# Will this change to a Trainium2 kernel pass its check?

The kernel runs 3 model parts in a row (qformer, siglip, santa) on the 8 cores of one Trainium2 chip. It is written with Tile and Bass and kept as a source tree under src/, which a build step joins into one file. The check builds it, runs it in the instruction-level simulator with the race detector on, and compares the outputs with a reference. The source before the change passes.

## The change

~~~diff
--- a/src/common/consts.py
+++ b/src/common/consts.py
@@ -14,7 +14,7 @@
         return nc.inline_tensor(np.eye(128, dtype=np.float32), name="eye"), half
     def fill(self, k, s):
         nc, pool = k.nc, s.pool
-        for view, value in ((self.ones[:], 1.0), (self.epses[:, 0:1], 1e-5), (self.epses[:, 1:2], 1e-6)):
+        for view, value in ((self.epses[:, 0:1], 1e-5), (self.epses[:, 1:2], 1e-6)):
             pool.settle()
             pool.did(nc.gpsimd.memset(view, value))
     def eps(self, value):
--- a/src/common/lines.py
+++ b/src/common/lines.py
@@ -29,7 +29,7 @@
         self.handed.add(tensor.name)
     def counted(self, sem, total, *tensors):
         self.done[(sem, total)] = [t[:] for t in tensors]
-        self.handed |= {t.name for t in tensors}
+        self.handed.update(t.name for t in tensors)
     def __enter__(self):
         self.guard = self.k.tc.tile_critical(name=self.name, done=self.done)
         self.guard.__enter__()
--- a/src/common/setup.py
+++ b/src/common/setup.py
@@ -2,25 +2,31 @@
 from src.qformer import heads
 from src.qformer import load as qformer_load
 def setup(k, p):
-    nc, c, act = k.nc, k.consts, k.nc.scalar
+    nc, c, act, sp = k.nc, k.consts, k.nc.scalar, k.nc.sync
     eye, half = c.tables(nc)
+    with Section(k, "tokens") as s:
+        act.dma_start(out=c.id32[:], in_=eye[:, :]).then_inc(k.eye_sem, 16)
+        for t, sem, (view, source) in zip(p.x_nat, k.x_sems, qformer_load.tokens(k, p)):
+            act.dma_start(out=view, in_=source).then_inc(sem, 16)
+            s.counted(sem, 16, t)
+        nc.vector.memset(k.warm.source[:], 1.0)
+        s.dve.did(nc.vector.memset(c.ones[:], 1.0))
+        nc.vector.wait_ge(k.eye_sem, 16)
+        s.dve.did(nc.vector.tensor_copy(c.ident[:], c.id32[:]))
     act.preload_act_table_set("natural_log_exp_and_others")
     with Section(k, "setup") as s:
-        act.dma_start(out=c.id32[:], in_=eye[:, :]).then_inc(k.eye_sem, 16)
         for view, source in qformer_load.first_vectors(k, k.stack):
             act.dma_start(out=view, in_=source).then_inc(k.setup_sem, 16)
-        k.act_pid = act.partition_id()
-        parts = qformer_load.own_vectors(k, p, k.stack, half)
-        for view, source in parts:
-            act.dma_start(out=view, in_=source).then_inc(k.setup_sem, 16)
-        s.counted(k.setup_sem, 16 * (len(k.stack.parts) + 1), k.stack.raw, p.row_v)
-        nc.vector.wait_ge(k.eye_sem, 16)
-        s.dve.did(nc.vector.tensor_copy(c.ident[:], c.id32[:]))
+        k.pid = sp.partition_id()
+        first, *others = qformer_load.own_vectors(k, p, k.stack, half)
+        for view, source in others:
+            sp.dma_start(out=view, in_=source).then_inc(k.setup_sem, 16)
+        s.counted(k.setup_sem, 16 * len(k.stack.parts), k.stack.raw)
         c.fill(k, s)
-        k.warm.fill(k, s)
         heads.zeros(k, s, p)
         s.pool.settle()
         s.pool.did(nc.gpsimd.memset(k.stack3.raw[:], 0.0))
+    return first
 def more_vectors(k, name, queue, sem, stack, extra=()):
     parts = [*stack.parts, *[x for _, *xs in extra for x in xs]]
     with Section(k, name) as s:
--- a/src/common/stream.py
+++ b/src/common/stream.py
@@ -12,7 +12,7 @@
             if gate is not None:
                 nc.sync.keepalive_nop([nc.sync.lower_ap(gate[:])])
             for view, source in parts:
-                nc.sync.dma_start(out=view, in_=source).then_inc(sem, 16)
+                nc.sync.dma_start(out=view, in_=source, max_dma_last_dim=self.k.dma_run).then_inc(sem, 16)
     def after(self, buffer):
         self.gate = buffer
 
--- a/src/common/warm.py
+++ b/src/common/warm.py
@@ -2,9 +2,6 @@
 class Warm:
     def __init__(self, put, dtype):
         self.source = put("warm", [128, 512], dtype)
-    def fill(self, k, s):
-        s.pool.settle()
-        return s.pool.did(k.nc.gpsimd.memset(self.source[:], 1.0))
 def warm(k, n):
     for _ in range(n):
         k.nc.tensor.matmul(k.arena.bank(BANK), lhsT=k.consts.ones[:], rhs=k.warm.source[:], start=True, stop=True)
--- a/src/qformer/inputs.py
+++ b/src/qformer/inputs.py
@@ -12,8 +12,7 @@
         line.wait(a)
         marks.append(line.did(copy(xT[:, :, slots, tokens], ps.rearrange("p j (c i) -> p j c i", c=slots.stop - slots.start))))
     return marks
-def turn_own(k, s, p, bank, free):
-    s.pe.wait(free)
+def turn_own(k, s, p, bank):
     ps, ins = turn_blocks(k, [p.x_own[:, 128 * j : 128 * j + 128] for j in range(6)], bank, 32)
     a = s.pe.did(ins)
     s.dve.wait(a)
--- a/src/qformer/layer.py
+++ b/src/qformer/layer.py
@@ -10,21 +10,20 @@
 BLOCKS = (128, 128, 128)
 def self_half(k, p):
     with Section(k, "q_self") as s:
-        warm(k, 8)
+        warm(k, 5)
         marks = inputs.turn_x(k, s, p)
         a = k.stack.turn(k, s, 6)
         for line in (s.act, s.dve, s.pool):
             line.wait(a)
         b = heads.mask_bias(k, s, p, "q_b_q", 0)
         s.act.wait(b)
-        marks = self_attention.project(k, s, p, marks)
-        fill = [lambda s: memory.turn(k, s, p, inputs.turn_own(k, s, p, 6, a))]
-        self_attention.run(k, s, p, marks, fill)
+        self_attention.run(k, s, p, self_attention.project(k, s, p, marks), lambda s: memory.turn(k, s, p, a))
     k.x.scatter("mix0", p.mix_got[0][:], p.mix_give[:])
 def first_out(k, p):
     with Section(k, "q_out0") as s:
         k.norm.meet(s, p.r, p.x_give, p.xb)
         s.pe.meet(p.w_o, 0, 1, 2)
+        own = inputs.turn_own(k, s, p, 3)
         keys = lambda b, *tiles: memory.keys(k, s, p, b, tiles)
         keys(0, 0, 1)
         ps, a = project(k, s, p.w_o, lambda c: p.mix_got[0][:, c, :], 8, 6, 0)
@@ -33,7 +32,7 @@
             memory.keys_out(k, s, p, 0, marks[-1])
             memory.keys_out(k, s, p, 1, keys(1, 0, 1, 2, 3))
         fill = [lambda s: keys(0, 2), lambda s: marks.append(keys(0, 3)), rest]
-        residual.close(k, s, p, ps, a, ("q_g_a", "q_b_a", None), fill)
+        residual.close(k, s, p, ps, (a, own), ("q_g_a", "q_b_a", None), fill)
     k.x.gather("x0", p.x_all[0][:], p.x_give[:].rearrange("p j t -> p (j t)"))
     k.x.scatter("k", p.kT[:], p.k_give[:])
 def values(k, p):
@@ -71,7 +70,7 @@
         warm(k, 8)
         ps, a = project(k, s, p.w_co, lambda c: p.mix_got[1][:, c, :], 8, 6, 0)
         fill = [lambda s: warm(k, 2), lambda s: warm(k, 3), lambda s: warm(k, 14)]
-        residual.close(k, s, p, ps, a, ("q_g_c", "q_b_c", "q_b_down"), fill)
+        residual.close(k, s, p, ps, (a,), ("q_g_c", "q_b_c", "q_b_down"), fill)
         k.nc.scalar.preload_act_table_set("gelu_apprx_tanh_and_others")
     k.x.gather("x1", p.x_all[1][:], p.x_give[:].rearrange("p j t -> p (j t)"))
 def close(k, s, p):
@@ -79,5 +78,5 @@
     s.pe.meet(*range(5))
     ps = k.arena.bank(0)[:, 0:192]
     a = s.pe.did(fold(k.nc, k.consts.ident, ps, p.y_got))
-    return residual.close(k, s, p, ps.rearrange("p (j t) -> p j t", t=32), a, ("q_g_m", "q_b_m", None), [lambda s: warm(k, 2), lambda s: warm(k, 3), lambda s: warm(k, 4)], end=True)
+    return residual.close(k, s, p, ps.rearrange("p (j t) -> p j t", t=32), (a,), ("q_g_m", "q_b_m", None), [lambda s: warm(k, 2), lambda s: warm(k, 3), lambda s: warm(k, 4)], end=True)
 
--- a/src/qformer/load.py
+++ b/src/qformer/load.py
@@ -8,37 +8,39 @@
         stack.add("q_" + n, k.ins["qformer_" + n][:], 6)
     return list(stack.parts)
 def own_vectors(k, p, stack, half):
-    own = own_columns(k.act_pid)
+    own = own_columns(k.pid)
     n = len(stack.parts)
-    for name in ("b_q", "b_k"):
+    for name in ("b_k", "b_q"):
         stack.add("q_" + name, k.ins["qformer_" + name][own], 1)
-    stack.add("mask", half[k.act_pid, :], 1)
-    return [*stack.parts[n:], (p.row_v[:], k.ins["qformer_b_v"][own].unsqueeze(0))]
+    stack.add("mask", half[k.pid, :], 1)
+    return [(p.row_v[:], k.ins["qformer_b_v"][own].unsqueeze(0)), *stack.parts[n:]]
 def later_vectors(k, p, stack):
-    i, row = k.ins, lambda ap: ap.unsqueeze(0)
-    stack.add("q_b_cq", i["qformer_b_cq"][own_columns(k.act_pid)], 1)
+    i = k.ins
+    stack.add("q_b_cq", i["qformer_b_cq"][own_columns(k.pid)], 1)
     for n in ("b_co", "g_c", "b_c", "b_down", "g_m", "b_m"):
         stack.add("q_" + n, i["qformer_" + n][:], 6)
     stack.add("q_b_up", i["qformer_b_up"][:], 3)
-    return [(p.rows, (p.rows[:, 0:768], row(i["qformer_b_ck"][:])), (p.rows[:, 768:1536], row(i["qformer_b_cv"][:])))]
-def tokens(k, p, st):
-    for t, (lo, hi) in zip(p.x_nat, ((0, 96), (96, 176), (176, 256))):
-        st.load(t, (t[:], k.ins["qformer_x"][lo:hi, :]))
-def first(k, p, st, pid):
-    x, own = k.ins["qformer_x"], own_columns(pid)
-    for n, t in (("w_k", p.w_k), ("w_q", p.w_q), ("w_v", p.w_v)):
+def memory_rows(k, p, st):
+    row = lambda name: k.ins["qformer_" + name][:].unsqueeze(0)
+    st.load(p.rows, (p.rows[:, 0:768], row("b_ck")), (p.rows[:, 768:1536], row("b_cv")))
+def tokens(k, p):
+    return [(t[:], k.ins["qformer_x"][lo:hi, :]) for t, (lo, hi) in zip(p.x_nat, ((0, 96), (96, 176), (176, 256)))]
+def first(k, p, st, row_v):
+    x, own = k.ins["qformer_x"], own_columns(k.pid)
+    for n, t in (("w_q", p.w_q), ("w_v", p.w_v)):
         st.load(t, (t[:], blocks(k, n)[:, :, own]))
-    st.load(p.x_own, (p.x_own[0:12, :], x[bass.ds(pid * 12, 12), :]), (p.x_own[12:32, :], x[bass.ds(pid * 20 + 96, 20), :]))
+    st.load(p.row_v, row_v)
+    st.load(p.x_own, (p.x_own[0:12, :], x[bass.ds(k.pid * 12, 12), :]), (p.x_own[12:32, :], x[bass.ds(k.pid * 20 + 96, 20), :]))
+    out_weights(k, "w_o", p.w_o, st)
     st.load(p.mem_nat, (p.mem_nat[:], k.ins["qformer_mem"][:, :]))
-    out_weights(k, "w_o", p.w_o, st)
+    memory_rows(k, p, st)
     st.load(p.w_ck, (p.w_ck[:], blocks(k, "w_ck")))
 def out_weights(k, name, t, st):
-    src = k.ins["qformer_" + name]
-    starts = [c // 2 * 192 + c % 2 * 64 for c in range(8)]
-    st.load(t, *[(t[:, c, :], src[at : at + 128, :]) for c, at in enumerate(starts)])
-def cross(k, p, st, pid):
+    src = k.ins["qformer_" + name].rearrange("(j r) c -> r j c", r=192)
+    st.load(t, *[(t[:, e::2, :], src[64 * e : 64 * e + 128, :, :]) for e in range(2)])
+def cross(k, p, st):
     st.load(p.w_cv, (p.w_cv[:], blocks(k, "w_cv")))
-    st.load(p.w_cq, (p.w_cq[:], blocks(k, "w_cq")[:, :, own_columns(pid)]))
+    st.load(p.w_cq, (p.w_cq[:], blocks(k, "w_cq")[:, :, own_columns(k.pid)]))
 def late(k, p, st):
     out_weights(k, "w_co", p.w_co, st)
     st.load(p.w_up, (p.w_up[:], blocks(k, "w_up")))
--- a/src/qformer/memory.py
+++ b/src/qformer/memory.py
@@ -4,12 +4,12 @@
 def starts(c):
     return c // 2 * 192 + c % 2 * 64
 def turn(k, s, p, free):
-    for lo, hi in ((0, 8), (8, 11)):
-        s.pe.wait(free)
-        ps, ins = turn_blocks(k, [p.mem_nat[:, 128 * j : 128 * j + 128] for j in range(lo, hi)], MEMORY[0], 128)
+    s.pe.wait(free)
+    for bank, (lo, hi) in ((MEMORY[0], (0, 8)), (7, (8, 11))):
+        ps, ins = turn_blocks(k, [p.mem_nat[:, 128 * j : 128 * j + 128] for j in range(lo, hi)], bank, 128)
         a = s.pe.did(ins)
         s.act.wait(a)
-        free = s.act.did(k.nc.scalar.copy(p.memT[:, lo:hi, :], ps))
+        s.act.did(k.nc.scalar.copy(p.memT[:, lo:hi, :], ps))
 def keys(k, s, p, b, tiles):
     nc, ps = k.nc, k.arena.bank(MEMORY[b])
     for t in tiles:
--- a/src/qformer/residual.py
+++ b/src/qformer/residual.py
@@ -4,7 +4,7 @@
 def close(k, s, p, ps, ready, names, fill=(), end=False):
     nc, dve, wide = k.nc, s.dve, k.wide
     gain, bias, following = names
-    out, mark = layer_norm(k, s, total(k, ps, p.xb, p.r), [ready], 6, 0, 32, 1e-5, lambda lo, hi: wide(gain, 32, lo, hi), 1, fill)
+    out, mark = layer_norm(k, s, total(k, ps, p.xb, p.r), ready, 6, 0, 32, 1e-5, lambda lo, hi: wide(gain, 32, lo, hi), 1, fill)
     dve.wait(mark)
     if end:
         return dve.did(nc.vector.tensor_tensor(p.y0T[:], out, wide(bias, 32), ALU.add))
--- a/src/qformer/self_attention.py
+++ b/src/qformer/self_attention.py
@@ -16,15 +16,20 @@
     keys = act.did(nc.scalar.activation(p.kT_self[:], kps, ACT.Identity, bias=k.col("q_b_k")))
     m = pe.did(chain(nc, qps, [(p.w_q[:, j, :], p.xT[:, j, :]) for j in range(6)]))
     units = heads.queries(k, s, p, qps, m, "q_b_q", 0)
-    for t in range(2):
+    made = []
+    def values(t):
         chain(nc, vps[:, t, :], [(p.xT[:, j, 128 * t : 128 * t + 128], p.w_v[:, j, :]) for j in range(6)], stop=False)
         m = pe.did(nc.tensor.matmul(vps[:, t, :], lhsT=ones[0:1, :], rhs=p.row_v[:], start=False, stop=True))
-    act.wait(m)
-    return keys, units, act.did(nc.scalar.copy(p.v_self[:], vps))
-def run(k, s, p, marks, fill):
-    keys, units, values = marks
+        if t:
+            act.wait(m)
+            made.append(act.did(nc.scalar.copy(p.v_self[:], vps)))
+    return keys, units, values, made
+def run(k, s, p, work, last):
+    keys, units, values, made = work
+    values(0)
     units = [(p.qz[:, u, :], p.kT_self[:], [keys, *units[u]]) for u in range(3)]
     groups = heads.whole(lambda t: p.v_self[:, t, :])
-    a = attend(k, s, units, 2, (groups, [values]), SCALE, SELF, k.attn.views(3, 2), heads.finish(k, s, p), fill)
+    fill = [lambda s: None, lambda s: values(1), lambda s: None, lambda s: None, last]
+    a = attend(k, s, units, 2, (groups, made), SCALE, SELF, k.attn.views(3, 2), heads.finish(k, s, p), fill)
     s.hand(p.mix_give, a)
 
--- a/src/schedule.py
+++ b/src/schedule.py
@@ -45,6 +45,8 @@
         columns = Columns(self.stack, self.stack2, self.stack3)
         self.col, self.wide = columns.col, columns.wide
         self.stream, self.warm = Stream(self), Warm(put, BF)
+        self.x_sems = [tc.alloc_semaphore(f"x{i}") for i in range(3)]
+        self.dma_run = None
         self.y0_all = self.nc.dram_tensor("y0_all", [256, 768], BF)
         self.y1_all = self.nc.dram_tensor("y1_all", [256, 1152], BF)
         self.w_rest = self.nc.dram_tensor("w_rest", [128, 1152], BF)
@@ -68,15 +70,14 @@
     p, s, t = QformerPlan(m), SiglipPlan(m), SantaPlan(m)
     with tc.manual_schedule():
         k.x = Exchanges(k, NAMES, [*p.shared(), *s.shared(), *t.shared(), k.y0_all, k.y1_all])
-        qformer_load.tokens(k, p, st)
-        setup(k, p)
-        pid = k.nc.sync.partition_id()
-        qformer_load.first(k, p, st, pid)
+        row_v = setup(k, p)
+        st.load(p.w_k, (p.w_k[:], qformer_load.blocks(k, "w_k")[:, :, qformer_load.own_columns(k.pid)]))
+        qformer_load.first(k, p, st, row_v)
         qformer.self_half(k, p)
-        more_vectors(k, "vectors2", k.nc.scalar, k.vector_sems[0], k.stack2, qformer_load.later_vectors(k, p, k.stack2))
+        more_vectors(k, "vectors2", k.nc.sync, k.vector_sems[0], k.stack2, qformer_load.later_vectors(k, p, k.stack2) or ())
         siglip_load.out_rest(k, st)
         st.after(p.mix_got[0])
-        qformer_load.cross(k, p, st, pid)
+        qformer_load.cross(k, p, st)
         qformer.first_out(k, p)
         qformer.values(k, p)
         st.after(p.x_all[0])
~~~

## Review

The diff moves inputs.turn_own from the fill list of self_half to first_out, drops its wait on free, gives it bank 3, and passes its mark to residual.close as a second member of ready. The hunk in src/qformer/layer.py leads here. Which PE work, banks and marks surround the call in self_half and first_out before the change?

~~~text
$ cat -n src/qformer/layer.py | sed -n '1,60p'
1	from concourse import mybir
2	from src.common.ffn import down, up
3	from src.common.lines import Section
4	from src.common.matmul import blocks_of, fold
5	from src.common.out_proj import project
6	from src.common.warm import warm
7	from src.qformer import cross_attention, heads, inputs, memory, residual, self_attention
8	from src.qformer.plan import CROSS, MEMORY, SELF
9	ALU = mybir.AluOpType
10	BLOCKS = (128, 128, 128)
11	def self_half(k, p):
12	    with Section(k, "q_self") as s:
13	        warm(k, 8)
14	        marks = inputs.turn_x(k, s, p)
15	        a = k.stack.turn(k, s, 6)
16	        for line in (s.act, s.dve, s.pool):
17	            line.wait(a)
18	        b = heads.mask_bias(k, s, p, "q_b_q", 0)
19	        s.act.wait(b)
20	        marks = self_attention.project(k, s, p, marks)
21	        fill = [lambda s: memory.turn(k, s, p, inputs.turn_own(k, s, p, 6, a))]
22	        self_attention.run(k, s, p, marks, fill)
23	    k.x.scatter("mix0", p.mix_got[0][:], p.mix_give[:])
24	def first_out(k, p):
25	    with Section(k, "q_out0") as s:
26	        k.norm.meet(s, p.r, p.x_give, p.xb)
27	        s.pe.meet(p.w_o, 0, 1, 2)
28	        keys = lambda b, *tiles: memory.keys(k, s, p, b, tiles)
29	        keys(0, 0, 1)
30	        ps, a = project(k, s, p.w_o, lambda c: p.mix_got[0][:, c, :], 8, 6, 0)
31	        marks = []
32	        def rest(s):
33	            memory.keys_out(k, s, p, 0, marks[-1])
34	            memory.keys_out(k, s, p, 1, keys(1, 0, 1, 2, 3))
35	        fill = [lambda s: keys(0, 2), lambda s: marks.append(keys(0, 3)), rest]
36	        residual.close(k, s, p, ps, a, ("q_g_a", "q_b_a", None), fill)
37	    k.x.gather("x0", p.x_all[0][:], p.x_give[:].rearrange("p j t -> p (j t)"))
38	    k.x.scatter("k", p.kT[:], p.k_give[:])
39	def values(k, p):
40	    with Section(k, "q_values") as s:
41	        a = k.stack2.turn(k, s, 4)
42	        s.dve.wait(a)
43	        s.dve.did(k.nc.vector.tensor_tensor(p.xb[:], p.xb[:], k.wide("q_b_co", 32), ALU.add))
44	        s.pool.wait(a)
45	        heads.mask_bias(k, s, p, "q_b_cq", 1)
46	        memory.values(k, s, p)
47	    k.x.scatter("v", p.v[:], p.v_give[:])
48	def cross_half(k, p):
49	    with Section(k, "q_cross") as s:
50	        k.attn.meet(s, p.mix_give, p.qz)
51	        s.pe.meet(p.w_cq, p.kT, *CROSS.banks())
52	        cross_attention.run(k, s, p)
53	    k.x.scatter("mix1", p.mix_got[1][:], p.mix_give[:])
54	def ffn(k, p, beside):
55	    with Section(k, "q_ffn") as s:
56	        beside(s)
57	        s.pe.meet(p.w_up, p.w_down, *range(7))
58	        s.act.meet(p.hid, p.y_give)
59	        s.dve.meet(p.y_give)
60	        marks = up(k, s, p.w_up, lambda j: blocks_of(p.x_all[1], 32, j), 6, BLOCKS, lambda m: k.col("q_b_up", m), p.hid, (0, 1, 2))
~~~

In first_out the PE meets p.w_o and banks 0, 1, 2 at line 27, then runs keys and project; bank 3, the new bank of turn_own, is absent from that meet. What does turn_own in src/qformer/inputs.py, whose hunk is in the diff, read and write, on which engines, and which mark does it return?

~~~text
$ cat -n src/qformer/inputs.py | sed -n '1,30p'
1	from concourse import mybir
2	from src.common.turn import turn_blocks
3	ALU = mybir.AluOpType
4	def turn_x(k, s, p):
5	    nc = k.nc
6	    xT = p.xT[:].rearrange("p j (c i) -> p j c i", i=32)
7	    marks = []
8	    for g, (rows, tokens, slots) in enumerate(((96, slice(0, 12), slice(0, 8)), (80, slice(12, 32), slice(0, 4)), (80, slice(12, 32), slice(4, 8)))):
9	        ps, ins = turn_blocks(k, [p.x_nat[g][:, 128 * j : 128 * j + 128] for j in range(6)], g, rows)
10	        a = s.pe.did(ins)
11	        line, copy = (s.act, nc.scalar.copy) if g == 1 else (s.dve, nc.vector.tensor_copy)
12	        line.wait(a)
13	        marks.append(line.did(copy(xT[:, :, slots, tokens], ps.rearrange("p j (c i) -> p j c i", c=slots.stop - slots.start))))
14	    return marks
15	def turn_own(k, s, p, bank, free):
16	    s.pe.wait(free)
17	    ps, ins = turn_blocks(k, [p.x_own[:, 128 * j : 128 * j + 128] for j in range(6)], bank, 32)
18	    a = s.pe.did(ins)
19	    s.dve.wait(a)
20	    return s.dve.did(k.nc.vector.tensor_tensor(p.xb[:], ps, k.wide("q_b_o", 32), ALU.add))
~~~

turn_own transposes p.x_own on the PE into the given bank, and the DVE writes p.xb from it and returns its own mark. The open points are bank 3 with its earlier users, p.xb write against its reader, and the PE wait on p.x_own. The hunk in src/common/lines.py leads here: how do meet, wait, did, hand and counted order things?

~~~text
$ cat -n src/common/lines.py | sed -n '1,60p'
1	import re
2	class Line:
3	    def __init__(self, engine, sem, psum):
4	        self.engine, self.sem, self.psum, self.n = engine, sem, psum, 0
5	    def did(self, ins):
6	        ins.then_inc(self.sem, 1)
7	        self.n += 1
8	        return self, self.n
9	    def wait(self, *marks):
10	        for line, n in marks:
11	            self.engine.wait_ge(line.sem, n)
12	    def meet(self, *tensors):
13	        tensors = [self.psum[t] if isinstance(t, int) else t for t in tensors]
14	        self.engine.clobber_nop([self.engine.lower_ap(t[:]) for t in tensors])
15	    def settle(self):
16	        if self.n:
17	            self.engine.wait_ge(self.sem, self.n)
18	class Section:
19	    def __init__(self, k, name):
20	        self.k, self.name, self.done, self.handed = k, name, {}, set()
21	        nc, psum = k.nc, k.arena.psum
22	        engines = {"pe": nc.tensor, "act": nc.scalar, "dve": nc.vector, "pool": nc.gpsimd}
23	        self.pe, self.act, self.dve, self.pool = (Line(e, k.sems[n], psum) for n, e in engines.items())
24	        self.lines = self.pe, self.act, self.dve, self.pool
25	    def hand(self, tensor, *marks):
26	        tensor = self.k.arena.psum[tensor] if isinstance(tensor, int) else tensor
27	        for line, n in marks:
28	            self.done.setdefault((line.sem, n), []).append(tensor[:])
29	        self.handed.add(tensor.name)
30	    def counted(self, sem, total, *tensors):
31	        self.done[(sem, total)] = [t[:] for t in tensors]
32	        self.handed |= {t.name for t in tensors}
33	    def __enter__(self):
34	        self.guard = self.k.tc.tile_critical(name=self.name, done=self.done)
35	        self.guard.__enter__()
36	        return self
37	    def __exit__(self, kind, value, trace):
38	        if kind is None:
39	            tensors = self.k.arena.tensors
40	            for line in self.lines:
41	                if not line.n:
42	                    continue
43	                body = " ".join(str(i) for i in self.k.nc.cur_bb.bb.instructions if str(i.engine) == str(line.engine.engine))
44	                named = dict.fromkeys(re.findall(r"sym_ap\(([^)]*)\)", body))
45	                rest = [tensors[n][:] for n in named if n in tensors and n not in self.handed]
46	                self.done.setdefault((line.sem, line.n), []).extend(rest)
47	        return self.guard.__exit__(kind, value, trace)
~~~

A Section tracks order by marks inside and by a done map handed to tile_critical outside; meet is a clobber_nop, and inside, both wait and settle issue wait_ge. The mark of turn_own now travels in ready through residual.close to layer_norm. What do lines 1 to 60 of src/common/norm.py, likely the home of layer_norm given k.norm in layer.py line 26, do with ready?

~~~text
$ cat -n src/common/norm.py | sed -n '1,60p'
1	from concourse import mybir
2	from src.common.arena import BF, F32
3	from src.common.matmul import chain
4	ALU = mybir.AluOpType
5	ACT = mybir.ActivationFunctionType
6	class Norm:
7	    def __init__(self, put):
8	        self.cen, self.out, self.sq = put("n_cen", [128, 288], F32), put("n_out", [128, 288], F32), put("n_sq", [128, 288], BF)
9	        self.near, self.rstd = put("n_near", [128, 288], BF), put("n_rstd", [128, 32], F32)
10	    def meet(self, s, *more):
11	        s.dve.meet(self.near, self.cen, self.sq, *more)
12	        s.act.meet(self.rstd)
13	        s.pool.meet(self.out)
14	def total(k, ps, xb, r):
15	    def make(view):
16	        out = r[:] if view is None else view
17	        ins = k.nc.vector.tensor_tensor(out, ps, xb[:], ALU.add)
18	        return (out, ins) if view is None else ins
19	    return make
20	def layer_norm(k, s, x, ready, own, twice, width, eps, gain, bank, fill=()):
21	    nc, norm, ones = k.nc, k.norm, k.consts.ones
22	    pe, act, dve, pool = s.pe, s.act, s.dve, s.pool
23	    n = own + twice
24	    view = lambda t, m: t[:, 0 : m * width].rearrange("p (j t) -> p j t", t=width)
25	    over = lambda ap, m: ap.unsqueeze(1).broadcast_to([128, m, width])
26	    cen, sq, out, rstd = view(norm.cen, own), view(norm.sq, own), view(norm.out, n), norm.rstd[:, 0:width]
27	    mean, var = (k.arena.bank(b)[:, 0:width] for b in (bank, bank + 1))
28	    fill, near = list(fill), x
29	    if callable(x):
30	        near, total = view(norm.near, own), x
31	        dve.wait(*ready)
32	        pe.wait(dve.did(total(near)))
33	        x, a = total(None)
34	        dve.wait(dve.did(a))
35	    else:
36	        pe.wait(*ready)
37	    if fill:
38	        fill.pop(0)(s)
39	    a = pe.did(chain(nc, mean, [(ones[:], near[:, j, :]) for j in [*range(own), *range(twice)]]))
40	    dve.wait(a)
41	    centered = dve.did(nc.vector.scalar_tensor_tensor(cen, over(mean, own), -1.0 / (128 * n), x, ALU.mult, ALU.add))
42	    pool.wait(centered)
43	    g = pool.did(nc.gpsimd.tensor_tensor(out[:, 0:own, :], cen, gain(0, own), ALU.mult))
44	    if twice:
45	        pool.settle()
46	        g = pool.did(nc.gpsimd.tensor_tensor(out[:, own:n, :], cen[:, 0:twice, :], gain(own, n), ALU.mult))
47	    dve.settle()
48	    a = dve.did(nc.vector.tensor_tensor(sq, cen, cen, ALU.mult))
49	    if fill:
50	        fill.pop(0)(s)
51	    pe.wait(a)
52	    a = pe.did(chain(nc, var, [(ones[:], sq[:, j, :]) for j in [*range(own), *range(twice)]]))
53	    act.wait(a)
54	    a = act.did(nc.scalar.activation(rstd, var, ACT.Ln, scale=1.0 / (128 * n), bias=k.consts.eps(eps)))
55	    act.wait(a)
56	    a = act.did(nc.scalar.activation(rstd, rstd, ACT.Exp, scale=-0.5))
57	    if fill:
58	        fill.pop(0)(s)
59	    dve.wait(a, g)
60	    return out, dve.did(nc.vector.tensor_tensor(out, out, over(rstd, n), ALU.mult))
~~~

Norm line 31 waits on every mark in ready before total reads p.xb, so the p.xb read in first_out is ordered after the DVE write, and mean and var take banks 1 and 2. Open are bank 3 in first_out and bank 7 in memory.turn. Which banks do SELF, MEMORY, CROSS and the BANK of warm hold, and who else takes banks?

~~~text
$ grep -rnE '\b(SELF|MEMORY|CROSS|BANK)\b|arena\.bank\(|residual\.close|x_sems|act_pid|warm\.fill|\.meet\(' src
src/common/turn.py:5:    ps = k.arena.bank(bank, BF)[:, 0 : n * rows].rearrange("p (j r) -> p j r", r=rows)
src/common/turn.py:12:    ps = k.arena.bank(bank, BF)[0:cols, 0 : 128 * n]
src/common/norm.py:11:        s.dve.meet(self.near, self.cen, self.sq, *more)
src/common/norm.py:12:        s.act.meet(self.rstd)
src/common/norm.py:13:        s.pool.meet(self.out)
src/common/norm.py:27:    mean, var = (k.arena.bank(b)[:, 0:width] for b in (bank, bank + 1))
src/common/warm.py:1:BANK = 7
src/common/warm.py:10:        k.nc.tensor.matmul(k.arena.bank(BANK), lhsT=k.consts.ones[:], rhs=k.warm.source[:], start=True, stop=True)
src/common/setup.py:12:        k.act_pid = act.partition_id()
src/common/setup.py:20:        k.warm.fill(k, s)
src/common/vectors.py:16:        ps = k.arena.bank(bank, BF)[:, 0 : self.rows]
src/common/ffn.py:8:        ps = k.arena.bank(banks[m % len(banks)])[0:n, 0:256]
src/common/ffn.py:21:        ps = k.arena.bank(banks[i % len(banks)])[:, 0 : 256 * n]
src/common/out_proj.py:5:    ps = k.arena.bank(bank)[:, 0 : nb * 32].rearrange("p (j t) -> p j t", t=32)
src/common/attend.py:26:            ps = k.arena.bank(rings.rows[i % len(rings.rows)])[:, 0 : 128 * each]
src/common/attend.py:43:            ps = k.arena.bank(rings.shifted[i % len(rings.shifted)])[:, 0 : 128 * each]
src/common/attend.py:57:        total = k.arena.bank(rings.sums[u % len(rings.sums)])[:, 0:128]
src/common/attend.py:67:        o = k.arena.bank(rings.outputs[u % len(rings.outputs)])
src/common/attend.py:89:        s.dve.meet(self.diag, self.maxes, self.recip, *more)
src/common/attend.py:90:        s.act.meet(self.pT)
src/qformer/self_attention.py:6:from src.qformer.plan import SELF
src/qformer/self_attention.py:28:    a = attend(k, s, units, 2, (groups, [values]), SCALE, SELF, k.attn.views(3, 2), heads.finish(k, s, p), fill)
src/qformer/layer.py:8:from src.qformer.plan import CROSS, MEMORY, SELF
src/qformer/layer.py:26:        k.norm.meet(s, p.r, p.x_give, p.xb)
src/qformer/layer.py:27:        s.pe.meet(p.w_o, 0, 1, 2)
src/qformer/layer.py:36:        residual.close(k, s, p, ps, a, ("q_g_a", "q_b_a", None), fill)
src/qformer/layer.py:50:        k.attn.meet(s, p.mix_give, p.qz)
src/qformer/layer.py:51:        s.pe.meet(p.w_cq, p.kT, *CROSS.banks())
src/qformer/layer.py:57:        s.pe.meet(p.w_up, p.w_down, *range(7))
src/qformer/layer.py:58:        s.act.meet(p.hid, p.y_give)
src/qformer/layer.py:59:        s.dve.meet(p.y_give)
src/qformer/layer.py:69:        k.norm.meet(s, p.r, p.x_give, p.xb)
src/qformer/layer.py:70:        s.pe.meet(p.w_co, 0, 1, 2)
src/qformer/layer.py:74:        residual.close(k, s, p, ps, a, ("q_g_c", "q_b_c", "q_b_down"), fill)
src/qformer/layer.py:78:    k.norm.meet(s, p.r, p.y0T)
src/qformer/layer.py:79:    s.pe.meet(*range(5))
src/qformer/layer.py:80:    ps = k.arena.bank(0)[:, 0:192]
src/qformer/layer.py:82:    return residual.close(k, s, p, ps.rearrange("p (j t) -> p j t", t=32), a, ("q_g_m", "q_b_m", None), [lambda s: warm(k, 2), lambda s: warm(k, 3), lambda s: warm(k, 4)], end=True)
src/qformer/plan.py:3:SELF = Rings(rows=(0, 1), shifted=(2, 3), sums=(5,), outputs=(4,))
src/qformer/plan.py:4:CROSS = Rings(rows=(0, 1), shifted=(2, 3), sums=(5,), outputs=(4, 6))
(83 lines in all)
~~~

Warm writes bank 7; SELF takes rows 0 and 1, shifted 2 and 3, sums 5, outputs 4; MEMORY's value did not print, being past the cut after 40 of 83 lines. The diff's run now gives attend five fills, the second calling values(1). When does attend in src/common/attend.py, named in that list, run each fill, and when does it wait on groups and made?

~~~text
$ cat -n src/common/attend.py | sed -n '1,80p'
1	from concourse import mybir
2	from src.common.arena import BF, F32
3	from src.common.matmul import chain
4	ALU = mybir.AluOpType
5	ACT = mybir.ActivationFunctionType
6	class Rings:
7	    def __init__(self, rows, shifted, sums, outputs):
8	        self.rows, self.shifted, self.sums, self.outputs = rows, shifted, sums, outputs
9	    def banks(self):
10	        return [*self.rows, *self.shifted, *self.sums, *self.outputs]
11	def attend(k, s, units, tiles, values, scale, rings, scratch, finish, fill=()):
12	    nc, ones, ident = k.nc, k.consts.ones, k.consts.ident
13	    pe, act, dve = s.pe, s.act, s.dve
14	    diag, pT, maxes, recip = scratch
15	    pieces = -(-tiles // 4)
16	    each = tiles // pieces
17	    groups, value_marks = values
18	    fill, read, turned, exped, freed, summed = list(fill), [], [], [], [], []
19	    def maxima(u):
20	        q, keys, ready = units[u]
21	        pe.wait(*ready)
22	        for c in range(pieces):
23	            i = u * pieces + c
24	            if i >= len(rings.rows):
25	                pe.wait(read[i - len(rings.rows)])
26	            ps = k.arena.bank(rings.rows[i % len(rings.rows)])[:, 0 : 128 * each]
27	            a = pe.did(nc.tensor.matmul(ps, lhsT=q, rhs=keys[:, 128 * each * c : 128 * each * (c + 1)], start=True, stop=True))
28	            dve.wait(a)
29	            read.append(dve.did(nc.vector.tensor_reduce(maxes[:, 2 * u + c : 2 * u + c + 1], ps, mybir.AxisListType.X, ALU.max)))
30	        top, a = maxes[:, 2 * u : 2 * u + 1], read[-1]
31	        if pieces == 2:
32	            dve.wait(a)
33	            a = dve.did(nc.vector.tensor_tensor(top, top, maxes[:, 2 * u + 1 : 2 * u + 2], ALU.max))
34	        dve.wait(a)
35	        turned.append(dve.did(nc.vector.tensor_scalar(diag[:, u, :], ident[:], top, -1.0, ALU.mult, ALU.mult)))
36	    def weights(u):
37	        q, keys, _ = units[u]
38	        pe.wait(turned[u])
39	        for c in range(pieces):
40	            i = u * pieces + c
41	            if i >= len(rings.shifted):
42	                pe.wait(exped[i - len(rings.shifted)])
43	            ps = k.arena.bank(rings.shifted[i % len(rings.shifted)])[:, 0 : 128 * each]
44	            shift = diag[:, u, :].unsqueeze(1).broadcast_to([128, each, 128])
45	            nc.tensor.matmul(ps, lhsT=ones[:], rhs=shift, start=True, stop=False)
46	            for t in range(each):
47	                at = 128 * (each * c + t)
48	                ins = nc.tensor.matmul(ps[:, 128 * t : 128 * t + 128], lhsT=keys[:, at : at + 128], rhs=q, start=False, stop=t == each - 1)
49	            a = pe.did(ins)
50	            act.wait(a)
51	            exped.append(act.did(nc.scalar.activation(pT[:, u, each * c : each * (c + 1), :], ps, ACT.Exp, scale=scale)))
52	    def weigh(u):
53	        if u >= len(rings.sums):
54	            pe.wait(summed[u - len(rings.sums)])
55	        if u >= len(rings.outputs):
56	            pe.wait(freed[u - len(rings.outputs)])
57	        total = k.arena.bank(rings.sums[u % len(rings.sums)])[:, 0:128]
58	        for c in range(pieces):
59	            pe.wait(exped[u * pieces + c])
60	            pairs = [(ones[:], pT[:, u, t, :]) for t in range(each * c, each * (c + 1))]
61	            ins = chain(nc, total, pairs, start=c == 0, stop=c == pieces - 1)
62	        a = pe.did(ins)
63	        r = recip[:, 128 * (u % 4) : 128 * (u % 4) + 128]
64	        dve.wait(a)
65	        summed.append(dve.did(nc.vector.reciprocal(r, total)))
66	        pe.wait(*value_marks)
67	        o = k.arena.bank(rings.outputs[u % len(rings.outputs)])
68	        for rows, cols, value in groups(u):
69	            ins = chain(nc, o[rows, cols], [(value(t), pT[:, u, t, :]) for t in range(tiles)])
70	        a = pe.did(ins)
71	        freed.append(finish(u, o, r, (summed[u], a)))
72	    n = len(units)
73	    for step in range(n + 2):
74	        if step < n:
75	            maxima(step)
76	        if fill:
77	            fill.pop(0)(s)
78	        if 0 <= step - 1 < n:
79	            weights(step - 1)
80	        if 0 <= step - 2:
~~~

Three units give steps 0 to 4; values(1) fills step 1 and the first weigh is reached at step 2, where pe.wait reads value_marks, the very list made; memory.turn fills step 4, formerly step 0. Which banks are MEMORY, and which tiles and bank placements does src/qformer declare, from line 8 of layer.py and the imports of plan?

~~~text
$ grep -rnE '^MEMORY|MEMORY =|MEMORY\[|x_own|x_nat|row_v|mem_nat|memT|\bxb\b|bank\(|banks|def put|counted|settle' src/qformer
src/qformer/self_attention.py:11:    kps, qps = a.bank(3)[:, 0:256], a.bank(4)[:, 0:256]
src/qformer/self_attention.py:12:    vps = a.bank(5)[:, 0:256].rearrange("p (t c) -> p t c", c=128)
src/qformer/self_attention.py:21:        m = pe.did(nc.tensor.matmul(vps[:, t, :], lhsT=ones[0:1, :], rhs=p.row_v[:], start=False, stop=True))
src/qformer/layer.py:26:        k.norm.meet(s, p.r, p.x_give, p.xb)
src/qformer/layer.py:43:        s.dve.did(k.nc.vector.tensor_tensor(p.xb[:], p.xb[:], k.wide("q_b_co", 32), ALU.add))
src/qformer/layer.py:51:        s.pe.meet(p.w_cq, p.kT, *CROSS.banks())
src/qformer/layer.py:69:        k.norm.meet(s, p.r, p.x_give, p.xb)
src/qformer/layer.py:80:    ps = k.arena.bank(0)[:, 0:192]
src/qformer/inputs.py:9:        ps, ins = turn_blocks(k, [p.x_nat[g][:, 128 * j : 128 * j + 128] for j in range(6)], g, rows)
src/qformer/inputs.py:17:    ps, ins = turn_blocks(k, [p.x_own[:, 128 * j : 128 * j + 128] for j in range(6)], bank, 32)
src/qformer/inputs.py:20:    return s.dve.did(k.nc.vector.tensor_tensor(p.xb[:], ps, k.wide("q_b_o", 32), ALU.add))
src/qformer/plan.py:5:MEMORY = (6, 5)
src/qformer/plan.py:9:        self.x_nat = [p("x_nat0", [96, 768], BF), p("x_nat1", [80, 768], BF), p("x_nat2", [80, 768], BF)]
src/qformer/plan.py:10:        self.x_own = p("x_own", [32, 768], BF)
src/qformer/plan.py:11:        self.mem_nat = p("mem_nat", [128, 1408], BF)
src/qformer/plan.py:23:        self.memT = p("memT", [128, 11, 128], BF)
src/qformer/plan.py:24:        self.row_v, self.rows = p("q_row_v", [1, 128], BF), p("q_rows", [1, 768 * 2], BF)
src/qformer/plan.py:34:        self.xb = p("xb", [128, 6, 32], F32)
src/qformer/memory.py:9:        ps, ins = turn_blocks(k, [p.mem_nat[:, 128 * j : 128 * j + 128] for j in range(lo, hi)], MEMORY[0], 128)
src/qformer/memory.py:12:        free = s.act.did(k.nc.scalar.copy(p.memT[:, lo:hi, :], ps))
src/qformer/memory.py:14:    nc, ps = k.nc, k.arena.bank(MEMORY[b])
src/qformer/memory.py:17:        chain(nc, here, [(p.w_ck[:, j, at : at + 128], p.memT[:, j, :]) for j in range(11)], stop=False)
src/qformer/memory.py:22:    ps = k.arena.bank(MEMORY[b])
src/qformer/memory.py:24:    s.hand(MEMORY[b], a)
src/qformer/memory.py:28:        ps = k.arena.bank(bank)[:, 0:384]
src/qformer/memory.py:29:        chain(nc, ps, [(p.memT[:, j, :], p.w_cv[:, j, 384 * b : 384 * b + 384]) for j in range(11)], stop=False)
src/qformer/load.py:16:    return [*stack.parts[n:], (p.row_v[:], k.ins["qformer_b_v"][own].unsqueeze(0))]
src/qformer/load.py:25:    for t, (lo, hi) in zip(p.x_nat, ((0, 96), (96, 176), (176, 256))):
src/qformer/load.py:31:    st.load(p.x_own, (p.x_own[0:12, :], x[bass.ds(pid * 12, 12), :]), (p.x_own[12:32, :], x[bass.ds(pid * 20 + 96, 20), :]))
src/qformer/load.py:32:    st.load(p.mem_nat, (p.mem_nat[:], k.ins["qformer_mem"][:, :]))
src/qformer/heads.py:17:        s.pool.settle()
src/qformer/heads.py:20:    s.pool.settle()
src/qformer/cross_attention.py:7:    ps = k.arena.bank(5)[:, 0:256]
src/qformer/residual.py:7:    out, mark = layer_norm(k, s, total(k, ps, p.xb, p.r), [ready], 6, 0, 32, 1e-5, lambda lo, hi: wide(gain, 32, lo, hi), 1, fill)
src/qformer/residual.py:13:    dve.did(nc.vector.tensor_tensor(p.xb[:], out, wide(bias, 32), ALU.add))
src/qformer/residual.py:15:        dve.settle()
src/qformer/residual.py:16:        dve.did(nc.vector.tensor_tensor(p.xb[:], p.xb[:], wide(following, 32), ALU.add))
~~~

MEMORY is (6, 5) and vps sits in bank 5, which sums share: weigh(0) waits exped[0], an ACT mark after the v_self copy, since fill line 76 precedes weights(0) at line 79, so bank 5 is ordered. Still open: p.x_own now lives into q_out0. Where does src/qformer/plan.py place x_own, mem_nat and p.rows, and what overlays them?

~~~text
$ cat -n src/qformer/plan.py | sed -n '1,60p'
1	from src.common.arena import BF, F32
2	from src.common.attend import Rings
3	SELF = Rings(rows=(0, 1), shifted=(2, 3), sums=(5,), outputs=(4,))
4	CROSS = Rings(rows=(0, 1), shifted=(2, 3), sums=(5,), outputs=(4, 6))
5	MEMORY = (6, 5)
6	class Plan:
7	    def __init__(self, m):
8	        p = m.early.put
9	        self.x_nat = [p("x_nat0", [96, 768], BF), p("x_nat1", [80, 768], BF), p("x_nat2", [80, 768], BF)]
10	        self.x_own = p("x_own", [32, 768], BF)
11	        self.mem_nat = p("mem_nat", [128, 1408], BF)
12	        self.w_ck, self.w_cv = (p(n, [128, 11, 768], BF) for n in ("w_ck", "w_cv"))
13	        p = m.outs.put
14	        self.w_o, self.w_co = (p(n, [128, 8, 768], BF) for n in ("w_o", "w_co"))
15	        p = m.kept.put
16	        self.y0T = p("y0T", [128, 6, 32], BF)
17	        self.y0 = p("y0", [32, 768], BF)
18	        p = m.work.put
19	        self.w_q, self.w_k, self.w_v, self.w_cq = (p(n, [128, 6, 128], BF) for n in ("w_q", "w_k", "w_v", "w_cq"))
20	        self.w_up = p("w_up", [128, 6, 384], BF)
21	        self.w_down = p("w_down", [128, 3, 768], BF)
22	        self.xT = p("xT", [128, 6, 256], BF)
23	        self.memT = p("memT", [128, 11, 128], BF)
24	        self.row_v, self.rows = p("q_row_v", [1, 128], BF), p("q_rows", [1, 768 * 2], BF)
25	        self.masked_bias = p("masked_bias", [128, 2], F32)
26	        self.qz = p("qz", [128, 3, 128], BF)
27	        self.kT = p("kT", [128, 8, 128], BF)
28	        self.v = p("v", [128, 8, 128], BF)
29	        self.kT_self = p("kT_self", [128, 256], BF)
30	        self.v_self = p("v_self", [128, 2, 128], BF)
31	        self.k_give, self.v_give = p("k_give", [128, 8, 128], BF), p("v_give", [128, 8, 128], BF)
32	        self.mix_give = p("mix_give", [128, 8, 32], BF)
33	        self.mix_got = [p(f"mix_got{n}", [128, 8, 32], BF) for n in (0, 1)]
34	        self.xb = p("xb", [128, 6, 32], F32)
35	        self.r = p("r", [128, 6, 32], F32)
36	        self.x_give = p("x_give", [128, 6, 32], BF)
37	        self.x_all = [p(f"x_all{n}", [128, 8, 6 * 32], BF) for n in (0, 1)]
38	        self.hid = p("hid", [128, 3, 256], BF)
39	        self.y_give = p("y_give", [128, 8, 6 * 32], BF)
40	        self.y_got = p("y_got", [128, 8, 6 * 32], BF)
41	    def shared(self):
42	        return [self.kT, self.v, *self.mix_got, *self.x_all, self.y_got]
~~~

Plan line 10 places x_own in m.early after three x_nat tiles with 768 BF values per row, with mem_nat, w_ck and w_cv behind it, so a tile overlaying early could hit x_own now that it is read in q_out0. From the diff's hunk in src/schedule.py: which loads and sections run between, and how are regions, semaphores and pid users set up?

~~~text
$ cat -n src/schedule.py | sed -n '24,103p'
24	NAMES = ("k", "v", "mix0", "x0", "mix1", "x1", "y", "y0", "s_x0", "s_mix", "s_x1", "s_y", "y1", "t_res", "t_h", "t_q", "t_mix", "t_y")
25	class Memory:
26	    def __init__(self, a):
27	        self.kept = a.region("kept", 25 * 1024)
28	        self.early = a.region("early", 42752)
29	        self.outs = a.region("outs", 24576)
30	        self.siglip = a.region("siglip", 29120)
31	        self.santa = a.region("santa", 24576)
32	        self.work = a.region("work", 62 * 1024)
33	        self.last = self.work.again(36 * 1024)
34	class State:
35	    def __init__(self, tc, ins, outs):
36	        self.tc, self.nc, self.ins, self.outs = tc, tc.nc, ins, outs
37	        self.arena = Arena(self.nc)
38	        self.memory = m = Memory(self.arena)
39	        put = m.kept.put
40	        self.sems = {n: tc.alloc_semaphore("line_" + n) for n in ("pe", "act", "dve", "pool")}
41	        self.eye_sem, self.setup_sem, self.v_row_sem = (tc.alloc_semaphore(n) for n in ("eye", "setup", "v_row"))
42	        self.vector_sems = [tc.alloc_semaphore(f"vectors{i}") for i in range(2)]
43	        self.consts, self.norm, self.attn = Consts(self, put), Norm(put), Scratch(put)
44	        self.stack, self.stack2, self.stack3 = Stack(put, "stack", 21), Stack(put, "stack2", 40), Stack(put, "stack3", 100)
45	        columns = Columns(self.stack, self.stack2, self.stack3)
46	        self.col, self.wide = columns.col, columns.wide
47	        self.stream, self.warm = Stream(self), Warm(put, BF)
48	        self.y0_all = self.nc.dram_tensor("y0_all", [256, 768], BF)
49	        self.y1_all = self.nc.dram_tensor("y1_all", [256, 1152], BF)
50	        self.w_rest = self.nc.dram_tensor("w_rest", [128, 1152], BF)
51	def between(k, p, s):
52	    with Section(k, "q_end") as sec:
53	        a = qformer.close(k, sec, p)
54	        siglip_residual.enter(k, sec, s, p.y0T, a)
55	    k.x.gather("s_x0", s.x_all[0][:], siglip.flat(s.x_give))
56	    natural(k, "y0_rows", p.y0T, p.y0, 6, (3,))
57	    k.x.gather_rows("y0", k.y0_all[:, :], p.y0[:])
58	def last(k, s, t):
59	    with Section(k, "s_end") as sec:
60	        santa_residual.enter(k, sec, t, s.y1T, siglip.close(k, sec, s))
61	    k.x.gather("t_h", t.h_all[:], siglip.flat(t.h_give))
62	    k.x.scatter("t_res", t.res_got[:], t.res_give[:].rearrange("p (s f) -> p s f", s=8))
63	    natural(k, "y1_rows", s.y1T, s.y1, 9, (4, 5))
64	    k.x.gather_rows("y1", k.y1_all[:, :], s.y1[:])
65	def run(tc, ins, outs):
66	    k = State(tc, ins, outs)
67	    m, st = k.memory, k.stream
68	    p, s, t = QformerPlan(m), SiglipPlan(m), SantaPlan(m)
69	    with tc.manual_schedule():
70	        k.x = Exchanges(k, NAMES, [*p.shared(), *s.shared(), *t.shared(), k.y0_all, k.y1_all])
71	        qformer_load.tokens(k, p, st)
72	        setup(k, p)
73	        pid = k.nc.sync.partition_id()
74	        qformer_load.first(k, p, st, pid)
75	        qformer.self_half(k, p)
76	        more_vectors(k, "vectors2", k.nc.scalar, k.vector_sems[0], k.stack2, qformer_load.later_vectors(k, p, k.stack2))
77	        siglip_load.out_rest(k, st)
78	        st.after(p.mix_got[0])
79	        qformer_load.cross(k, p, st, pid)
80	        qformer.first_out(k, p)
81	        qformer.values(k, p)
82	        st.after(p.x_all[0])
83	        qformer_load.late(k, p, st)
84	        siglip_load.out_weights(k, s, st)
85	        siglip_load.vectors(k, k.stack3)
86	        more_vectors(k, "vectors3", k.nc.sync, k.vector_sems[1], k.stack3, santa_load.vectors(k, t, k.stack3))
87	        qformer.cross_half(k, p)
88	        st.after(p.mix_got[1])
89	        siglip_load.loads(k, s, st)
90	        qformer.second_out(k, p)
91	        st.after(p.x_all[1])
92	        siglip_load.ffn_weights(k, s, st, ("w_up",))
93	        qformer.ffn(k, p, lambda sec: pack(k, sec, s))
94	        st.after(p.y_got)
95	        siglip_load.ffn_weights(k, s, st, ("w_down",))
96	        santa_load.cache(k, "k_past", t.k_nat, st)
97	        between(k, p, s)
98	        st.after(s.x_all[0])
99	        santa_load.cache(k, "v_past", t.v_nat, st)
100	        santa_load.loads(k, t, st, ("w_k", "w_v"))
101	        siglip.attention(k, s)
102	        st.after(s.mix_got)
103	        santa_load.loads(k, t, st, ("w_q", "w_o"))
~~~

Between self_half and first_out run vectors2, siglip_load.out_rest and cross; Memory names early and only work with again in those lines. Still open: whether out_rest writes early bytes under x_own, whether a removed pid or act_pid is still used, and whether another residual.close caller passes a bare mark. Which lines of src answer that?

~~~text
$ grep -rnE '\.early|\.again|w_rest|[^_a-z.]pid\b|act_pid|residual import|residual\.close|def out_rest|turn_own|memory\.turn|later_vectors|def close|max_dma|out_weights|wait_ge' src
src/schedule.py:28:        self.early = a.region("early", 42752)
src/schedule.py:33:        self.last = self.work.again(36 * 1024)
src/schedule.py:50:        self.w_rest = self.nc.dram_tensor("w_rest", [128, 1152], BF)
src/schedule.py:73:        pid = k.nc.sync.partition_id()
src/schedule.py:74:        qformer_load.first(k, p, st, pid)
src/schedule.py:76:        more_vectors(k, "vectors2", k.nc.scalar, k.vector_sems[0], k.stack2, qformer_load.later_vectors(k, p, k.stack2))
src/schedule.py:79:        qformer_load.cross(k, p, st, pid)
src/schedule.py:84:        siglip_load.out_weights(k, s, st)
src/common/lines.py:11:            self.engine.wait_ge(line.sem, n)
src/common/lines.py:17:            self.engine.wait_ge(self.sem, self.n)
src/common/setup.py:12:        k.act_pid = act.partition_id()
src/common/setup.py:17:        nc.vector.wait_ge(k.eye_sem, 16)
src/common/exchange.py:23:    def close(self):
src/qformer/layer.py:21:        fill = [lambda s: memory.turn(k, s, p, inputs.turn_own(k, s, p, 6, a))]
src/qformer/layer.py:36:        residual.close(k, s, p, ps, a, ("q_g_a", "q_b_a", None), fill)
src/qformer/layer.py:74:        residual.close(k, s, p, ps, a, ("q_g_c", "q_b_c", "q_b_down"), fill)
src/qformer/layer.py:77:def close(k, s, p):
src/qformer/layer.py:82:    return residual.close(k, s, p, ps.rearrange("p (j t) -> p j t", t=32), a, ("q_g_m", "q_b_m", None), [lambda s: warm(k, 2), lambda s: warm(k, 3), lambda s: warm(k, 4)], end=True)
src/qformer/inputs.py:15:def turn_own(k, s, p, bank, free):
src/qformer/plan.py:8:        p = m.early.put
src/qformer/load.py:2:def own_columns(pid):
src/qformer/load.py:3:    return bass.ds(pid // 2 * 192 + pid % 2 * 64, 128)
src/qformer/load.py:11:    own = own_columns(k.act_pid)
src/qformer/load.py:15:    stack.add("mask", half[k.act_pid, :], 1)
src/qformer/load.py:17:def later_vectors(k, p, stack):
src/qformer/load.py:19:    stack.add("q_b_cq", i["qformer_b_cq"][own_columns(k.act_pid)], 1)
src/qformer/load.py:27:def first(k, p, st, pid):
src/qformer/load.py:28:    x, own = k.ins["qformer_x"], own_columns(pid)
src/qformer/load.py:31:    st.load(p.x_own, (p.x_own[0:12, :], x[bass.ds(pid * 12, 12), :]), (p.x_own[12:32, :], x[bass.ds(pid * 20 + 96, 20), :]))
src/qformer/load.py:33:    out_weights(k, "w_o", p.w_o, st)
src/qformer/load.py:35:def out_weights(k, name, t, st):
src/qformer/load.py:39:def cross(k, p, st, pid):
src/qformer/load.py:41:    st.load(p.w_cq, (p.w_cq[:], blocks(k, "w_cq")[:, :, own_columns(pid)]))
src/qformer/load.py:43:    out_weights(k, "w_co", p.w_co, st)
src/qformer/residual.py:4:def close(k, s, p, ps, ready, names, fill=(), end=False):
src/santa/projections.py:16:    nc.sync.wait_ge(a[0].sem, a[1])
src/santa/plan.py:9:        p = m.outs.again().put
src/siglip/layer.py:43:def close(k, s, p):
src/siglip/plan.py:10:        p = m.santa.again().put
src/siglip/plan.py:12:        self.w_o = m.early.again().put("s_w_o", [128, 9, 1152], BF)
(45 lines in all)
~~~

Besides Plan, the printed 40 of 45 lines show early reused by s_w_o at siglip/plan.py line 12, loaded at schedule line 84 after the x_all[0] gate; out_rest gets only k and st. Printed pid uses and residual.close calls are covered by the diff; five lines stayed unprinted. Does dma_start accept max_dma_last_dim as Stream now passes it, and what does None do?

~~~text
$ grep -rnE max_dma_last_dim lib/concourse
(library or docs, not printed)
~~~

The grep pointed to bass_primitives_rust.pyi line 410, where the parameter may be None, and bass_core_rust.pyi line 749, where it is an int with a default; which belongs to dma_start was not shown and stays open. Still open is the later x_own wait: does Stream in src/common/stream.py give each load its own semaphore, or reuse one that x_own's reader still needs?

~~~text
$ cat -n src/common/stream.py | sed -n '1,20p'
1	SLOTS = 8
2	class Stream:
3	    def __init__(self, k):
4	        self.k, self.turn, self.gate = k, 0, None
5	        self.ring = [k.tc.alloc_semaphore(f"ring{i}") for i in range(SLOTS)]
6	    def load(self, tensor, *parts, reads=()):
7	        sem, nc = self.ring[self.turn % SLOTS], self.k.nc
8	        self.turn += 1
9	        gate, self.gate = self.gate, None
10	        tensors = [t[:] for t in (tensor, gate, *reads) if t is not None]
11	        with self.k.tc.tile_critical(name=f"load{self.turn}", done={(sem, 16 * len(parts)): tensors}):
12	            if gate is not None:
13	                nc.sync.keepalive_nop([nc.sync.lower_ap(gate[:])])
14	            for view, source in parts:
15	                nc.sync.dma_start(out=view, in_=source).then_inc(sem, 16)
16	    def after(self, buffer):
17	        self.gate = buffer
~~~

Stream does not give each load its own semaphore: eight ring slots rotate. In the new order x_own takes slot 4, next taken by w_co, loaded in late after st.after(x_all[0]). w_ck takes slot 0 again before q_self reads w_k; previously the ninth load, w_o, likewise reused x_nat0's slot 0. How Tile orders that reuse was not read. Does the changed kernel pass with this and the None default open?

## Verdict

1. The change moves turn_own into first_out on bank 3, splits the self-attention values, uses bank 7 in memory.turn and reorders loads.
2. p.xb: a section boundary ordered it before. Now own is in ready; norm.py line 31 waits on it before total reads p.xb. Closed.
3. Bank 3, the main risk: attend reads it on ACT (exp, line 51). PE meets bank 2, also read by that exp; lines.py lines 45-46 attach unhanded tiles to the final ACT count, so that wait likely covers bank 3. PE work issued after norm.py line 32 follows the DVE read of bank 3.
4. Bank 5: values(1) runs at step 1, before weights(0). PE's exped[0] wait (attend.py line 59) follows the v_self copy on ACT. value_marks is the list made, filled before weigh(0). Closed.
5. Banks 6 and 7: SELF omits both; warm writes 7 on PE. The stack mark still guards 6, and both copies wait on their transposes.
6. x_own bytes: s_w_o reuses early, loaded after the x_all[0] gate. out_rest receives no SiglipPlan, so it likely leaves early alone.
7. Ring: x_own's slot 4 returns with w_co, behind that gate. Slot 0 passes from w_k to w_ck before q_self; Tile's handling is unread and open, as is dma_start with None. Both are likely harmless.
8. out_weights covers the same rows: 192j + 64e. setup_sem now totals 16 per stack part; row_v's load no longer counts on it.

Forecast: passes.

## The check

~~~text
tile_stack_qformer_siglip_santa.py: 42 modules, 1347 lines
Relative error of output 0 in the simulator: 3.462e-03
Relative error of output 1 in the simulator: 4.530e-03
Relative error of output 2 in the simulator: 5.234e-03
1 passed
~~~

## What the pass rests on

The check passed, with relative errors of 3.462e-03, 4.530e-03 and 5.234e-03. The new safety candidate is own in ready: turn_own writes p.xb on the DVE and total reads it on the DVE, so only norm.py line 31 stands between them if program order is not enough. Do the docs say whether one engine's consecutive instructions need a semaphore for the race detector?

~~~text
$ grep -rnE 'same engine|same-engine|own semaphore|back-to-back|pipelin.*(race|hazard|order)|race detector' docs
(library or docs, not printed)
~~~

The grep answered in part: the vector page, 02-vector-engine.md lines 313 to 354, says that, as measured on trn2 under default relaxed ordering and with no semaphore between, the drain after a DVE instruction did not protect two reads by the very next one (a reduced [P,1] statistic taken as its scalar operand, and a copy of the tail of the tile just written); its model of held instructions lets some start only after all earlier Vector work has finished. Is the read of p.xb by total such a held instruction?

~~~text
$ cat -n docs/trainium-docs/engines/02-vector-engine.md | sed -n '322,358p'
(library or docs, not printed)
~~~

The held rule, a model, stands in lines 335 to 341 of that page and compares start quadrants; p.xb, stack columns, r and full-height PSUM views likely all start at quadrant 0, so total is likely not held. That own matters rests on no other wait linking the pair. Does project in src/common/out_proj.py, imported in layer.py, make its PE mark a wait on the DVE?

~~~text
$ cat -n src/common/out_proj.py | sed -n '1,20p'
1	from concourse import mybir
2	from src.common.matmul import chain
3	ALU = mybir.AluOpType
4	def project(k, s, w, mix, n_in, nb, bank):
5	    ps = k.arena.bank(bank)[:, 0 : nb * 32].rearrange("p (j t) -> p j t", t=32)
6	    for j in range(nb):
7	        ins = chain(k.nc, ps[:, j, :], [(w[:, c, 128 * j : 128 * j + 128], mix(c)) for c in range(n_in)])
8	    return ps, s.pe.did(ins)
~~~

The held rule leaves total likely not held, and the PE mark of project is under inspection in out_proj.py. keys(0, 0, 1) stands between turn_own and project in layer.py. Does memory.keys in src/qformer/memory.py make the PE wait on the DVE, or put a DVE instruction between the p.xb write and its read?

~~~text
$ cat -n src/qformer/memory.py | sed -n '1,26p'
1	from src.common.matmul import chain
2	from src.common.turn import turn_blocks
3	from src.qformer.plan import MEMORY
4	def starts(c):
5	    return c // 2 * 192 + c % 2 * 64
6	def turn(k, s, p, free):
7	    s.pe.wait(free)
8	    for bank, (lo, hi) in ((MEMORY[0], (0, 8)), (7, (8, 11))):
9	        ps, ins = turn_blocks(k, [p.mem_nat[:, 128 * j : 128 * j + 128] for j in range(lo, hi)], bank, 128)
10	        a = s.pe.did(ins)
11	        s.act.wait(a)
12	        s.act.did(k.nc.scalar.copy(p.memT[:, lo:hi, :], ps))
13	def keys(k, s, p, b, tiles):
14	    nc, ps = k.nc, k.arena.bank(MEMORY[b])
15	    for t in tiles:
16	        at, here = starts(4 * b + t), ps[:, 128 * t : 128 * t + 128]
17	        chain(nc, here, [(p.w_ck[:, j, at : at + 128], p.memT[:, j, :]) for j in range(11)], stop=False)
18	        ins = nc.tensor.matmul(here, lhsT=p.rows[:, at : 128 + at], rhs=k.consts.ones[0:1, :], start=False, stop=True)
19	    return s.pe.did(ins)
20	def keys_out(k, s, p, b, ready):
21	    s.act.wait(ready)
22	    ps = k.arena.bank(MEMORY[b])
23	    a = s.act.did(k.nc.scalar.copy(p.k_give[:, 4 * b : 4 * b + 4, :], ps.rearrange("p (s r) -> p s r", r=128)))
24	    s.hand(MEMORY[b], a)
25	def values(k, s, p):
26	    nc = k.nc
~~~

Neither function waits on the DVE or issues a DVE instruction: out_proj.py lines 4 to 8 and memory.py lines 13 to 19 hold PE work and end in a PE mark. The p.xb write and its read in total are thus tied by own alone on the printed lines. With own taken out of ready, does the race detector report p.xb in q_out0?

In first_out, own is the DVE mark of turn_own's write of p.xb. As a member of ready it makes norm.py line 31 wait for that write before total reads p.xb on the DVE. Program order on the DVE likely does not order this pair, and the PE mark a of project carries no DVE wait. Without own, total can read p.xb before turn_own's result has landed, so the check should fail as a data race.

~~~diff
--- a/src/qformer/layer.py
+++ b/src/qformer/layer.py
@@ -32,7 +32,7 @@
             memory.keys_out(k, s, p, 0, marks[-1])
             memory.keys_out(k, s, p, 1, keys(1, 0, 1, 2, 3))
         fill = [lambda s: keys(0, 2), lambda s: marks.append(keys(0, 3)), rest]
-        residual.close(k, s, p, ps, (a, own), ("q_g_a", "q_b_a", None), fill)
+        residual.close(k, s, p, ps, (a,), ("q_g_a", "q_b_a", None), fill)
     k.x.gather("x0", p.x_all[0][:], p.x_give[:].rearrange("p j t -> p (j t)"))
     k.x.scatter("k", p.kT[:], p.k_give[:])
 def values(k, p):
~~~

The build likely succeeds and the run likely stops with the race detector's RaceCondition on xb, between turn_own's DVE write and the DVE read by total, both in section q_out0.

~~~text
tile_stack_qformer_siglip_santa.py: 42 modules, 1347 lines
E   concourse.bass_interp.WorkerRaceCondition: Worker process crashed during simulation: 1 (exit code 1), 2 (exit code 1), 3 (exit code 1), 4 (exit code 1), 5 (exit code 1), 6 (exit code 1), 7 (exit code 1), 8 (exit code 1)
E   Worker 1 raised bass_rust.RaceCondition: Single-core race (core 0)
E   READ(timed_kernel/xb_146) without proper synchronization with prior op WRITE(timed_kernel/xb_146) which is DVE instruction #22, but this READ is only synchronized with DVE instructions through #21.
E   Prior Instruction I-494 : DVE TensorTensor wait:S[DMAHOSTGEN0_88]>=16 out=[dt.float32@timed_kernel/xb_146_set:[[192, 128], [1, 192]]] in=[dt.bfloat16@bank3_set:[[1024, 128], [1, 192]], dt.float32@timed_kernel/stack_cols_108_set:[[21, 128], [1, 6], [0, 32]]] op=AluOpType.add  update:S[line_dve]++1 layer=timed_kernel
E   Current Instruction I-568 : DVE TensorTensor wait:S[line_pe]>=25 out=[dt.bfloat16@timed_kernel/n_near_101_set:[[288, 128], [1, 192]]] in=[dt.float32@bank0_set:[[512, 128], [1, 192]], dt.float32@timed_kernel/xb_146_set:[[192, 128], [1, 192]]] op=AluOpType.add  update:S[line_dve]++1 layer=timed_kernel
E   Prior WRITE AP: PhysicalAccessPattern(ap=[[192, 128], [1, 192]], offset=0, dtype=dt.float32, dynamic_ap_info=None, memref='timed_kernel/xb_146', memsetref='timed_kernel/xb_146_set', shape_register=None, bass_ap=None)
E   Current READ AP: PhysicalAccessPattern(ap=[[192, 128], [1, 192]], offset=0, dtype=dt.float32, dynamic_ap_info=None, memref='timed_kernel/xb_146', memsetref='timed_kernel/xb_146_set', shape_register=None, bass_ap=None)
E   Shadow view of prior WRITE:230
E   Shadow view of current READ:230
E   Prior Instruction Traceback:
E     File "test_sim_stack_qformer_siglip_santa.py", line 1161, in test_tile_stack_qformer_siglip_santa
E       _rtest()
E     File "test_sim_stack_qformer_siglip_santa.py", line 867, in test_tile_stack_qformer_siglip_santa
E       _ret = tile_stack_qformer_siglip_santa_kernel(tc, ins, outs)
E     File "src/main.py:13, in tile_stack_qformer_siglip_santa_kernel
E       schedule__run(tc, ins, outs)
E     File "src/schedule.py:81, in schedule__run
E       qformer_layer__first_out(k, p)
E     File "src/qformer/layer.py:26, in qformer_layer__first_out
E       own = qformer_inputs__turn_own(k, s, p, 3)
E     File "src/qformer/inputs.py:19, in qformer_inputs__turn_own
E       return s.dve.did(k.nc.vector.tensor_tensor(p.xb[:], ps, k.wide("q_b_o", 32), qformer_inputs__ALU.add))
E   Current Instruction Traceback:
E     File "test_sim_stack_qformer_siglip_santa.py", line 1161, in test_tile_stack_qformer_siglip_santa
E       _rtest()
E     File "test_sim_stack_qformer_siglip_santa.py", line 867, in test_tile_stack_qformer_siglip_santa
E       _ret = tile_stack_qformer_siglip_santa_kernel(tc, ins, outs)
E     File "src/main.py:13, in tile_stack_qformer_siglip_santa_kernel
E       schedule__run(tc, ins, outs)
E     File "src/schedule.py:81, in schedule__run
E       qformer_layer__first_out(k, p)
E     File "src/qformer/layer.py:35, in qformer_layer__first_out
E       qformer_residual__close(k, s, p, ps, (a,), ("q_g_a", "q_b_a", None), fill)
E     File "src/qformer/residual.py:7, in qformer_residual__close
E       out, mark = common_norm__layer_norm(k, s, common_norm__total(k, ps, p.xb, p.r), ready, 6, 0, 32, 1e-5, lambda lo, hi: wide(gain, 32, lo, hi), 1, fill)
E     File "src/common/norm.py:32, in common_norm__layer_norm
E       pe.wait(dve.did(total(near)))
E     File "src/common/norm.py:17, in make
E       ins = k.nc.vector.tensor_tensor(out, ps, xb[:], common_norm__ALU.add)
E   caused by RuntimeError: in instruction I-568: OpDebugInfo(OpDebugInfoData { op_name: None, tensorizer_id: None, filename: Some("tile_stack_qformer_siglip_santa.py"), lineno: Some(260), bass_funcname: Some("common_norm__total.<locals>.make"), kernel_name: Some("test_tile_stack_qformer_siglip_santa:timed_kernel"), 
E   (The other workers' errors are in this exception's `raised`, and on stderr.)
1 failed
~~~

## Why

In src/qformer/layer.py, first_out now calls turn_own, whose DVE instruction writes xb from bank 3, and passes its mark own in ready through residual.close. Line 31 of src/common/norm.py makes the DVE wait on that mark before total reads xb; this version passed. With own alone removed, the check ended in a RaceCondition: worker 1 reported the read of xb in I-568, which waited on line_pe, against the write in I-494. The runs do not isolate what orders bank 3, bank 7 or the reused ring semaphores in src/common/stream.py.

In these versions, the first read of xb by total in q_out0 held where turn_own's DVE write stood in the earlier section q_self, or in q_out0 with a DVE wait on its mark, and failed where both stood in q_out0 with just project's PE mark in ready.

Read before the verdict: src/qformer/layer.py:1-60, src/qformer/inputs.py:1-30, src/common/lines.py:1-60, src/common/norm.py:1-60, src/common/attend.py:1-80, src/qformer/plan.py:1-60, src/schedule.py:24-103, src/common/stream.py:1-20.
